# Will this change to a Trainium2 kernel pass its check?

The kernel runs 3 model parts in a row (wan, longf, mobilellm) on the 8 cores of one Trainium2 chip. It is written with Tile and Bass and kept as a source tree under src/, which a build step joins into one file. The check builds it, runs it in the instruction-level simulator with the race detector on, and compares the outputs with a reference. The source before the change passes.

## The change

~~~diff
--- a/src/common/attend.py
+++ b/src/common/attend.py
@@ -1,4 +1,4 @@
-from src.common.base import ACT, ALU, AX
+from src.common.base import ACT, ALU, AX, EXP_SET
 from src.common.warm import warm
 class Unit:
     def __init__(self, q, keys, values, out, store, scale=None, masks=()):
@@ -98,6 +98,7 @@
             self.freed[bank] = u.store(self.s.dve)
     def run(self):
         last = len(self.units) - 1
+        self.s.act.engine.preload_act_table_set(EXP_SET)
         for n in range(last + 4):
             for m in ([n] if self.wide else [0, 1] if n == 0 else [n + 1]):
                 if m <= last:
@@ -116,6 +117,8 @@
                 self.turn(n - 2)
             if 0 <= n - 3 <= last:
                 self.mix(n - 3)
+                if not self.wide:
+                    warm(self.kit, self.s, 3 + (n - 3) % 2, 1)
     def finish(self, *read):
         kit, s = self.kit, self.s
         s.finish(s.dve, kit.sb["att_stat"], kit.sb["diag"], *kit.ps, kit.sb["ident"], kit.sb["prob_t"])
--- a/src/longf/attention.py
+++ b/src/longf/attention.py
@@ -9,6 +9,7 @@
     with section(kit, "longf projections") as s:
         pe, dve, act = s.pe, s.dve, s.act
         w = s.weights("l_qkv")
+        pad(s, dve, sb["l_mix_all"])
         for f in range(C.KT):
             tokens = dve.did(nc.vector.tensor_copy(sb["l_xt"][:, f, :, :], token_major(sb["l_x"][:])[:, f, :, :]))
         for half in range(2):
@@ -54,8 +55,7 @@
     sb = kit.sb
     with scatter(kit, [(sb["l_mix_all"][:, 0:8 * OWN].rearrange("p (r u) -> p r u", u=OWN), sb["l_mix"][:])], "R p (S u) -> S p R u"):
         with section(kit, "longf attention") as s:
-            pad(s, s.dve, sb["l_mix_all"])
-            pipe = Attend(kit, s, [unit(kit, s, n) for n in range(2 * C.TILES)], False, lambda n: 5 + n // 2 % 2, [(7, 4)] * 3)
+            pipe = Attend(kit, s, [unit(kit, s, n) for n in range(2 * C.TILES)], False, lambda n: 5 + n // 2 % 2, [(7, 3)] * 2)
             pipe.run()
             pipe.finish(sb["l_q"], sb["l_k"], sb["l_v"], sb["upper"], sb["lower"])
             s.finish(s.dve, sb["l_mix"])
--- a/src/longf/config.py
+++ b/src/longf/config.py
@@ -12,7 +12,7 @@
     ("l_xs", [128, KT, OWN], BF, "w_down", "l_in"), ("l_x", [128, 8, KT, OWN], BF, "w_down", "l_qkv"), ("l_xt", [128, KT, 8, OWN], BF, "l_qkv", "l_qkv"),
     ("l_res", [OWN, D], BF, "w_down", "l_o"),
     ("l_q", [128, T], BF, "l_qkv", "l_attn"), ("l_k", [128, T], BF, "l_qkv", "l_attn"), ("l_v", [128, TILES, 128], BF, "l_qkv", "l_attn"),
-    ("l_stat", [128, 32], F32, "l_qkv", "m_o"), ("l_mix", [128, T], BF, "l_attn", "l_o"), ("l_mix_all", [128, 8 * OWN + 48], BF, "l_attn", "l_o"),
+    ("l_stat", [128, 32], F32, "l_qkv", "m_o"), ("l_mix", [128, T], BF, "l_attn", "l_o"), ("l_mix_all", [128, 8 * OWN + 48], BF, "l_qkv", "l_o"),
     ("l_z", [OWN, D], F32, "l_o", "l_down"), ("l_x1", [OWN, D], F32, "l_o", "l_down"), ("l_x1b", [OWN, D], BF, "l_o", "l_o"),
     *((f"l_x1t{j}", [128, 3, OWN], BF, "l_o", "l_up") for j in range(2)), ("l_hid", [128, HT * OWN + 48], BF, "l_up", "l_down"),
     ("y1", [OWN, D], BF, "l_down", "m_o"), ("l_sq", [OWN, D], BF, "l_down", "l_down"),
--- a/src/mobilellm/attention.py
+++ b/src/mobilellm/attention.py
@@ -23,6 +23,7 @@
     with section(kit, "mobilellm projections") as s:
         pe, dve, act = s.pe, s.dve, s.act
         warm(kit, s, 7, 24)
+        pad(s, dve, sb["m_mix_all"])
         copied = []
         for f in range(6):
             line, dst, src = (dve, act)[f % 2], sb["m_xt"][:, f, :, :], token_major(sb["m_yt"][:])[:, f, :, :]
@@ -83,9 +84,8 @@
     dst = sb["m_mix_all"][:, 0:16 * OWN].rearrange("p (a r u) -> p a r u", a=2, u=OWN)
     with scatter(kit, [(dst, sb["m_mix"][:])], "R p a (S u) -> S p a R u"):
         with section(kit, "mobilellm attention") as s:
-            pad(s, s.dve, sb["m_mix_all"])
             bank = lambda n: 7 if n % 3 == 2 else 5 + n // 3 % 2
-            pipe = Attend(kit, s, [unit(kit, n) for n in range(12)], False, bank, [(6, 4)] * 3)
+            pipe = Attend(kit, s, [unit(kit, n) for n in range(12)], False, bank, [(6, 3)] * 2)
             pipe.run()
             pipe.finish(sb["m_qa"], sb["m_qb"], sb["m_k"], sb["m_v"], sb["lower"])
             s.finish(s.dve, sb["m_mix"])
--- a/src/mobilellm/config.py
+++ b/src/mobilellm/config.py
@@ -14,7 +14,7 @@
     ("m_ra", [128, 2, 256], BF, "m_qkv", "m_qkv"), ("m_rb", [128, 2, 256], BF, "m_qkv", "m_qkv"), ("m_rot", [128, 4, 6, 64], BF, "m_qkv", "m_qkv"),
     ("m_qa", [128, T], BF, "m_qkv", "m_attn"), ("m_qb", [64, T], BF, "m_qkv", "m_attn"), ("m_k", [128, T], BF, "m_qkv", "m_attn"),
     ("m_v", [128, 4, 64], BF, "m_qkv", "m_attn"),
-    ("m_mix", [128, 2, 640], BF, "l_up", "m_o"), ("m_mix_all", [128, 16 * OWN + 48], BF, "m_attn", "m_o"),
+    ("m_mix", [128, 2, 640], BF, "l_up", "m_o"), ("m_mix_all", [128, 16 * OWN + 48], BF, "m_qkv", "m_o"),
     ("m_x1", [OWN, D], F32, "m_o", "m_out"), ("m_sq", [OWN, D], BF, "m_o", "m_o"), ("m_h", [OWN, D], BF, "m_o", "m_o"), ("m_hs", [128, KT, OWN], BF, "m_o", "m_up"),
     ("m_ht", [128, 8, KT, OWN], BF, "m_o", "m_up"), ("m_sg", [128, 3, T], BF, "m_up", "m_up"), ("m_hid", [128, 3, T], BF, "m_up", "m_down"),
     *((f"m_part{j}", [128, 8, 3, OWN], BF, "m_down", "m_out") for j in range(3)), *((f"m_part_all{j}", [128, 24 * OWN + 48], BF, "m_down", "m_out") for j in range(3)),
--- a/src/schedule.py
+++ b/src/schedule.py
@@ -41,8 +41,8 @@
     norm.rope_tables(kit)
     qkv.queries(kit)
     qkv.keys(kit)
+    mod.second(kit)
     qkv.values(kit)
-    mod.second(kit)
     qkv.turned_keys(kit)
     qkv.turned_queries(kit)
     late_loads(kit)
--- a/src/wan/config.py
+++ b/src/wan/config.py
@@ -60,7 +60,7 @@
     w_a, w_b = (ins["wan_w_mod"][:, ds(kit.pid_sp % 2 * n + at, n)] for at, n in ((0, D), (3072, 2 * D)))
     first = [block(f"w_mod_a{k // 2}", rows(w_a, k, n), (n, D)) for k, n in ((0, 2), (2, 1))]
     rest = [block(f"w_mod_b{k}", rows(w_b, k, 1), (1, 2 * D)) for k in range(3)]
-    out += first + grouped("q") + grouped("k") + grouped("ck") + grouped("v") + grouped("cv") + rest
+    out += first + grouped("q") + grouped("k") + grouped("ck") + rest + grouped("v") + grouped("cv")
     w_o = ins["wan_w_o"][:, :].rearrange("(g h p) c -> p g h c", h=3, p=128)
     out += [block(f"w_o{i}", w_o[:, i % 2 * 2:i % 2 * 2 + 2, i // 2, :], (2, D)) for i in range(6)]
     for name in ("cq", "co"):
~~~

## Review

The diff moves mod.second before qkv.values in src/schedule.py, adds preload_act_table_set and a warm call in Attend.run, and starts the two mix_all tiles earlier. First src/common/attend.py: which PSUM banks does Attend use, and what does the list of pairs passed last to Attend mean?

~~~text
$ cat -n src/common/attend.py | sed -n '1,80p'
1	from src.common.base import ACT, ALU, AX
2	from src.common.warm import warm
3	class Unit:
4	    def __init__(self, q, keys, values, out, store, scale=None, masks=()):
5	        self.q, self.keys, self.values, self.out, self.store, self.scale, self.masks = q, keys, values, out, store, scale, masks
6	        self.width = sum(k.shape[1] for k in keys)
7	class Attend:
8	    def __init__(self, kit, s, units, wide, out_bank, heat=(), upto=None):
9	        self.upto = upto
10	        self.kit, self.s, self.units, self.wide, self.out_bank, self.heat = kit, s, units, wide, out_bank, heat
11	        self.scored, self.topped, self.exped, self.ready, self.turned, self.emptied, self.mixed = ({} for _ in range(7))
12	        self.freed = {}
13	    def scores_at(self, n):
14	        return self.kit.pair(n % 2) if self.wide else self.kit.bank(n % 3)
15	    def turned_at(self, n):
16	        return self.kit.pair(2) if self.wide else self.kit.bank(3 + n % 2)
17	    def scores(self, n):
18	        pe, u = self.s.pe, self.units[n]
19	        back = 2 if self.wide else 3
20	        if n >= back:
21	            pe.after(self.s.act, self.exped[n - back])
22	        p, at = self.scores_at(n), 0
23	        for k in u.keys:
24	            width = k.shape[1]
25	            masks = [(b, m) for b, m in u.masks if at <= 128 * b < at + width]
26	            last = pe.engine.matmul(p[:, at:at + width], lhsT=u.q, rhs=k, start=True, stop=not masks)
27	            for j, (b, m) in enumerate(masks):
28	                last = pe.engine.matmul(p[:, 128 * b:128 * b + 128], lhsT=self.kit.sb["ident"][:], rhs=self.kit.sb[m][:], start=False, stop=j == len(masks) - 1)
29	            at += width
30	        self.scored[n] = pe.did(last)
31	    def column(self, n, j):
32	        return self.kit.sb["att_stat"][:, 4 * (n % 4) + j:4 * (n % 4) + j + 1]
33	    def top(self, n):
34	        dve, u = self.s.dve, self.units[n]
35	        dve.after(self.s.pe, self.scored[n])
36	        if n >= 4:
37	            dve.after(self.s.act, self.exped[n - 4])
38	        self.topped[n] = dve.did(dve.engine.tensor_reduce(out=self.column(n, 0), in_=self.scores_at(n)[:, 0:u.width], axis=AX.X, op=ALU.max, negate=True))
39	        if u.scale is not None:
40	            dve.after(dve)
41	            self.topped[n] = dve.did(dve.engine.tensor_tensor(out=self.column(n, 0), in0=self.column(n, 0), in1=u.scale, op=ALU.mult))
42	    def exp(self, n):
43	        act, u = self.s.act, self.units[n]
44	        act.after(self.s.dve, self.topped[n])
45	        if n >= 3:
46	            act.after(self.s.pe, self.turned[n - 3])
47	        if n >= 4:
48	            act.after(self.s.dve, self.ready[n - 4])
49	        scale = 1.0 if u.scale is None else u.scale
50	        self.exped[n] = act.did(act.engine.activation(self.prob(n), self.scores_at(n)[:, 0:u.width], ACT.Exp, scale=scale, bias=self.column(n, 0), accum_out=self.column(n, 1)))
51	    def prob(self, n):
52	        return self.kit.sb["prob"][:, n % 3, 0:self.units[n].width]
53	    def diagonal(self, n):
54	        dve = self.s.dve
55	        dve.after(self.s.act, self.exped[n])
56	        if n >= 3:
57	            dve.after(self.s.pe, self.turned[n - 3])
58	        dve.did(dve.engine.reciprocal(out=self.column(n, 2), in_=self.column(n, 1)))
59	        dve.after(dve)
60	        diag = self.kit.sb["diag"][:, n % 3, :]
61	        self.ready[n] = dve.did(dve.engine.tensor_scalar(out=diag, in0=self.kit.sb["ident"][:], scalar1=self.column(n, 2), scalar2=None, op0=ALU.mult))
62	    def turn(self, n):
63	        pe, act, dve, u = self.s.pe, self.s.act, self.s.dve, self.units[n]
64	        pe.after(dve, self.ready[n])
65	        back = 1 if self.wide else 2
66	        if n >= back:
67	            for line, count in self.emptied[n - back]:
68	                pe.after(line, count)
69	        t, prob, ends = self.turned_at(n), self.prob(n), {}
70	        for b in range(u.width // 128):
71	            last = pe.engine.matmul(t[:, b * 128:(b + 1) * 128], lhsT=prob[:, b * 128:(b + 1) * 128], rhs=self.kit.sb["diag"][:, n % 3, :], start=True, stop=True)
72	            if b == 3:
73	                ends[512] = pe.did(last)
74	        ends[u.width] = self.turned[n] = ends.get(u.width) or pe.did(last)
75	        out = self.kit.sb["prob_t"][:, n % 3, 0:u.width]
76	        split = [(act, 0, 512), (dve, 512, 1024)] if self.wide and n % 2 else [(act, 0, u.width)]
77	        self.emptied[n] = []
78	        for line, lo, hi in split:
79	            if n >= 3:
80	                line.after(pe, self.mixed[n - 3])
~~~

Printed lines 13 to 17 give narrow units score banks 0 to 2 and turned banks 3 and 4, and waits stand between lines 20 and 80; the pairs passed as heat are only stored so far. The new warm writes bank 3 + (n - 3) % 2 after mix(n - 3). From this file's cut at line 80: does mix wait for emptied before that warm, and how is heat used?

~~~text
$ cat -n src/common/attend.py | sed -n '80,130p'
80	                line.after(pe, self.mixed[n - 3])
81	            line.after(pe, ends[hi])
82	            copy = line.engine.activation(out[:, lo:hi], t[:, lo:hi], ACT.Copy) if line is act else line.engine.tensor_copy(out[:, lo:hi], t[:, lo:hi])
83	            self.emptied[n].append((line, line.did(copy)))
84	    def mix(self, n):
85	        pe, u = self.s.pe, self.units[n]
86	        bank = self.out_bank(n)
87	        if bank in self.freed:
88	            pe.after(self.s.dve, self.freed[bank])
89	        for line, count in self.emptied[n]:
90	            pe.after(line, count)
91	        blocks = len(u.values)
92	        for b, v in enumerate(u.values):
93	            rhs = self.kit.sb["prob_t"][:, n % 3, b * 128:(b + 1) * 128]
94	            last = pe.engine.matmul(u.out, lhsT=v, rhs=rhs, start=b == 0, stop=b == blocks - 1)
95	        self.mixed[n] = pe.did(last)
96	        if u.store:
97	            self.s.dve.after(pe, self.mixed[n])
98	            self.freed[bank] = u.store(self.s.dve)
99	    def run(self):
100	        last = len(self.units) - 1
101	        for n in range(last + 4):
102	            for m in ([n] if self.wide else [0, 1] if n == 0 else [n + 1]):
103	                if m <= last:
104	                    self.scores(m)
105	            if n == 0:
106	                self.s.refill(self.s.pe, self.scored[0], self.upto)
107	            if n < len(self.heat):
108	                warm(self.kit, self.s, *self.heat[n])
109	            if 0 <= n - 1 <= last:
110	                self.exp(n - 1)
111	            if 0 <= n - 2 <= last:
112	                self.diagonal(n - 2)
113	            if n <= last:
114	                self.top(n)
115	            if 0 <= n - 2 <= last:
116	                self.turn(n - 2)
117	            if 0 <= n - 3 <= last:
118	                self.mix(n - 3)
119	    def finish(self, *read):
120	        kit, s = self.kit, self.s
121	        s.finish(s.dve, kit.sb["att_stat"], kit.sb["diag"], *kit.ps, kit.sb["ident"], kit.sb["prob_t"])
122	        s.finish(s.act, kit.sb["prob"], kit.sb["prob_t"], *kit.ps)
123	        s.finish(s.pe, kit.sb["prob"], kit.sb["ident"], kit.sb["prob_t"], kit.sb["heat"], *read)
~~~

Printed lines 89 and 90 make PE wait for emptied(n - 3) in mix, ahead of the new warm on that unit's bank, and line 108 hands heat pairs to warm. The diff's EXP_SET, warm, pad and Attend come next: where does each stand across src, and which other Attend users are narrow?

~~~text
$ grep -rnE 'EXP_SET|preload_act_table|def warm|def pad|Attend\(|warm\(|"heat"|pad\(|mod\.second|mod\.first|mix_all' src
src/wan/norm.py:1:from src.common.base import ACT, ALU, EXP_SET
src/wan/norm.py:33:            nc.scalar.preload_act_table_set(EXP_SET)
src/wan/norm.py:34:            warm(kit, s, 2, 8)
src/wan/norm.py:40:            mod.first(kit, s)
src/wan/norm.py:47:            s.finish(s.pe, sb["heat"], kit.ps[1])
src/wan/norm.py:74:        warm(kit, s, 4, 8)
src/wan/norm.py:85:        s.finish(pe, sb["x_half0"], sb["x_half1"], sb["ident"], sb["ident_f"], sb["mod_a_rows"], sb["heat"], kit.ps[2])
src/wan/cross.py:83:        warm(kit, s, 4, 8)
src/wan/cross.py:92:        warm(kit, s, 7, 3)
src/wan/cross.py:96:        warm(kit, s, 6, 3)
src/wan/cross.py:101:        s.finish(s.pe, sb["memkv_all"], sb["p2"], sb["p2_t"], sb["heat"], *(sb[f"q2_t{c}"] for c in range(3)))
src/wan/config.py:43:    *((f"mix{h}", [128, 8, 64], BF, "w_attn", "w_mix") for h in range(3)), *((f"mix_all{h}", [128, 8, 64], BF, "w_attn", "w_o") for h in range(3)),
src/wan/output.py:7:    return kit.sb[f"mix_all{k % 3}"][:, 2 * (k // 3):2 * (k // 3) + 2, :]
src/wan/output.py:28:        s.finish(pe, *(sb[f"mix_all{h}"] for h in range(3)), sb["brow"], sb["ones_sq"], sb["x1_b"], sb["ident"])
src/wan/cross_output.py:15:            warm(kit, s, 6, 12)
src/wan/cross_output.py:47:            s.finish(pe, *(sb[f"cmix{c}"] for c in range(3)), sb["brow"], sb["ones_sq"], sb["x2_h"], sb["ident"], sb["heat"])
src/wan/attention.py:22:    with scatter(kit, [(sb[f"mix_all{h}"][:], sb[f"mix{h}"][:]) for h in range(C.HEADS)], "R p S j -> S p R j"):
src/wan/attention.py:24:            pipe = Attend(kit, s, [unit(kit, s, n) for n in range(C.HEADS * C.TILES)], True, lambda n: 6 + n % 2, HEAT)
src/mobilellm/config.py:17:    ("m_mix", [128, 2, 640], BF, "l_up", "m_o"), ("m_mix_all", [128, 16 * OWN + 48], BF, "m_attn", "m_o"),
src/mobilellm/rows.py:1:from src.common.base import ACT, ALU, AX, EXP_SET
src/mobilellm/rows.py:16:            nc.scalar.preload_act_table_set(EXP_SET)
src/mobilellm/rows.py:17:            warm(kit, s, 6, 16)
src/mobilellm/rows.py:24:                last = nc.tensor.matmul(banks[c], lhsT=wide_block(sb["m_mix_all"], (8 * a + r) * OWN, rows), rhs=views[r][0:rows, a, cut(c)], start=r == 0 and a == 0, stop=r == 5 and a == 1)
src/mobilellm/rows.py:29:            warm(kit, s, 6, 16)
src/mobilellm/rows.py:44:            s.finish(pe, sb["m_mix_all"], sb["m_h"], sb["ident"], sb["heat"], kit.ps[3])
src/mobilellm/rows.py:50:        warm(kit, s, 4, 20)
src/mobilellm/rows.py:69:        s.finish(pe, sb["heat"], kit.ps[2], sb["ident"], sb["m_wffn"], sb["m_ht"])
src/mobilellm/rows.py:78:                pad(s, s.pool, sb[f"m_part_all{j}"])
src/mobilellm/attention.py:25:        warm(kit, s, 7, 24)
src/mobilellm/attention.py:67:        s.finish(pe, sb["m_xt"], sb["m_wqkv"], sb["m_rot"], sb["ident"], sb["heat"], kit.ps[3])
src/mobilellm/attention.py:83:    dst = sb["m_mix_all"][:, 0:16 * OWN].rearrange("p (a r u) -> p a r u", a=2, u=OWN)
src/mobilellm/attention.py:86:            pad(s, s.dve, sb["m_mix_all"])
src/mobilellm/attention.py:88:            pipe = Attend(kit, s, [unit(kit, n) for n in range(12)], False, bank, [(6, 4)] * 3)
src/schedule.py:4:from src.common.base import EXP_SET, POOL, Kit
src/schedule.py:45:    mod.second(kit)
src/schedule.py:65:    nc.scalar.preload_act_table_set(EXP_SET)
src/schedule.py:84:    nc.scalar.preload_act_table_set(EXP_SET)
src/common/warm.py:1:def warm(kit, s, bank, count):
src/common/warm.py:3:        kit.nc.tensor.matmul(kit.bank(bank), lhsT=kit.sb["ident"][:], rhs=kit.sb["heat"][:], start=True, stop=True)
src/common/base.py:9:EXP_SET = "natural_log_exp_and_others"
(60 lines in all)
~~~

Printed warm.py line 3 is a bare PE matmul and no longf or pad definition line was in the 40 printed of 60; of the narrow users this listing shows mobilellm line 88 with heat in bank 6, and the diff shows longf's with heat in bank 7. Schedule line 45 calls mod.second in the hunk that moves it. In src/wan/mod.py: what tiles, banks and weight blocks does second touch?

~~~text
$ cat -n src/wan/mod.py | sed -n '1,60p'
1	from src.common.base import ACT, ALU, BF
2	from src.common.exchange import gather
3	from src.common.lines import section
4	from src.wan import config as C
5	def load(kit, s):
6	    sb, ins, act = kit.sb, kit.ins, kit.nc.scalar
7	    s.load("load_a", sb["cond_row"], [(sb["cond_row"][:], ins["wan_cond"][:, :])], act)
8	    rows, blocks = sb["vec_rows"], lambda x: x.rearrange("(a b) -> a b", b=128)
9	    s.load("load_a", rows, [
10	        (rows[0:72, :], blocks(ins["wan_b_mod"][:])), (rows[72:89, :], blocks(ins["wan_b_up"][0:2176])),
11	        (rows[89:90, :], blocks(ins["wan_b_up"][2112:2240])),
12	    ], act)
13	def partial(kit, s, names, per, blocks, psum):
14	    views = [s.weights(n) for n in names]
15	    for b in range(blocks):
16	        for k in range(3):
17	            w = views[k // per][:, k % per, b * 128:b * 128 + 128]
18	            last = kit.nc.tensor.matmul(psum[:, b:b + 1], lhsT=w, rhs=kit.sb["cond"][:, k:k + 1], start=k == 0, stop=k == 2)
19	    s.pe.did(last)
20	    for n in names:
21	        s.drop(n, hold=True)
22	def rows_out(kit, s, cols, psum, rows, psum_out):
23	    nc = kit.nc
24	    s.dve.after(s.pe)
25	    s.dve.did(nc.vector.tensor_copy(cols, psum))
26	    s.pe.after(s.dve)
27	    s.pe.did(nc.tensor.transpose(psum_out, cols, kit.sb["ident_f"][:]))
28	    s.dve.after(s.pe)
29	    s.dve.did(nc.vector.tensor_copy(rows, psum_out))
30	def add_up(kit, s, rows, psum):
31	    n = rows.shape[0]
32	    for t in range(2):
33	        for g in range(4):
34	            out = psum[:, n * t:n * t + n]
35	            last = kit.nc.tensor.matmul(out, lhsT=rows[:, 2 * g + t, :], rhs=kit.sb["ident_f"][0:n, 0:n], start=g == 0, stop=g == 3)
36	    return s.pe.did(last)
37	def vectors(kit, s):
38	    nc, sb, (pe, dve, act) = kit.nc, kit.sb, (s.pe, s.dve, s.act)
39	    cond, vecs = kit.bank(7)[:, 0:3], kit.bank16(6)[:, 0:90]
40	    for k in range(3):
41	        last = nc.tensor.matmul(cond[:, k:k + 1], lhsT=sb["cond_row"][0:1, k * 128:k * 128 + 128], rhs=sb["ones_sq"][0:1, 0:1], start=True, stop=True)
42	    act.after(pe, pe.did(last))
43	    act.did(nc.scalar.activation(sb["cond"][:], cond, ACT.Silu))
44	    s.finish(act, kit.ps[3])
45	    pe.did(nc.tensor.transpose(vecs, sb["vec_rows"][:, :], sb["ident"][0:90, 0:90]))
46	    dve.after(pe)
47	    dve.did(nc.vector.tensor_copy(sb["vecs"][:], vecs))
48	    s.finish(dve, sb["vecs"], kit.ps[3])
49	    pe.after(act)
50	    s.finish(pe, sb["cond_row"], sb["vec_rows"], sb["ident"], sb["ones_sq"])
51	def first(kit, s):
52	    sb = kit.sb
53	    cols, rows = kit.bank(5)[:, 0:12], kit.bank(4)[0:12, 0:128]
54	    partial(kit, s, ["w_mod_a0", "w_mod_a1"], 2, 12, cols)
55	    rows_out(kit, s, sb["mod_a"][:], cols, sb["mod_a_row"][:], rows)
56	    s.finish(s.dve, sb["mod_a"], sb["mod_a_row"], kit.ps[2])
57	    s.finish(s.pe, sb["cond"], sb["ident_f"])
58	def spread_first(kit):
59	    return gather(kit, [(kit.sb["mod_a_rows"][:], kit.sb["mod_a_row"][:])], "R p f -> S p R f")
60	def apply_first(kit, s, psum):
~~~

Printed lines 13 to 21 show partial taking weights by name and dropping each with hold=True; second lies below line 60 and is not yet seen. The config hunk reorders the blocks that s.weights and s.drop consume, so next src/common/stream.py: do weights and drops require the stream's order, and what does hold defer?

~~~text
$ cat -n src/common/stream.py | sed -n '1,80p'
1	from src.common.arena import RING_SLOTS, SLOT_BYTES
2	class Load:
3	    def __init__(self, name, shape, parts):
4	        size = 2
5	        for d in shape:
6	            size *= d
7	        assert size <= SLOT_BYTES, (name, size)
8	        self.name, self.shape, self.parts = name, shape, parts
9	PIECE = 512
10	WHOLE = 1537
11	def pieces(dst, src):
12	    n = dst.shape[-1]
13	    parts = -(-n // PIECE)
14	    if parts == 1 or n % parts or n >= WHOLE:
15	        return [(dst, src)]
16	    size = n // parts
17	    at = (slice(None),) * (len(dst.shape) - 1)
18	    return [(dst[(*at, slice(i * size, (i + 1) * size))], src[(*at, slice(i * size, (i + 1) * size))]) for i in range(parts)]
19	def block(name, src, shape):
20	    return Load(name, shape, lambda view: [(view, src)])
21	class Stream:
22	    def __init__(self, kit, loads):
23	        self.nc, self.slots, self.loads = kit.nc, kit.sb.ring, loads
24	        self.at = {load.name: i for i, load in enumerate(loads)}
25	        assert len(self.at) == len(loads)
26	        self.issued, self.released = 0, 0
27	        self.sems = [kit.tc.alloc_semaphore(f"slot{i}") for i in range(RING_SLOTS)]
28	    def view(self, i):
29	        load = self.loads[i]
30	        n = 1
31	        for d in load.shape:
32	            n *= d
33	        flat = self.slots[i % RING_SLOTS][:, 0:n]
34	        dims = " ".join(f"d{j}" for j in range(len(load.shape)))
35	        return flat.rearrange(f"p ({dims}) -> p {dims}", **{f"d{j}": d for j, d in enumerate(load.shape)})
36	    def issue(self, count=0):
37	        i = self.issued
38	        for dst, src in (piece for pair in self.loads[i].parts(self.view(i)) for piece in pieces(*pair)):
39	            self.nc.sync.dma_start(out=dst, in_=src).then_inc(self.sems[i % RING_SLOTS], 16)
40	            count += 16
41	        self.issued += 1
42	        return count
43	    def slot(self, name):
44	        return self.at[name] % RING_SLOTS
45	    def free(self, upto):
46	        ready = self.issued < min(self.at[upto] if upto else len(self.loads), self.released + RING_SLOTS)
47	        return self.issued % RING_SLOTS if ready else None
48	    def release(self, name):
49	        assert self.at[name] == self.released, (name, self.loads[self.released].name)
50	        self.released += 1
51	    def get(self, name):
52	        i = self.at[name]
53	        assert self.released <= i < self.issued, (name, i, self.released, self.issued)
54	        return self.view(i)
~~~

Printed stream.py lines 48 to 53 assert stream order when a block is released and residency when it is taken, line 46 limits issue by ring slots, and line 27 gives one semaphore per slot; hold is not in these lines. section, s.weights and s.drop come, by mod.py line 3, from src/common/lines.py: when is a held slot refilled, which counts wait, and what do after, did and finish set?

~~~text
$ cat -n src/common/lines.py | sed -n '1,80p'
1	from contextlib import contextmanager
2	class Line:
3	    def __init__(self, engine, sem):
4	        self.engine, self.sem, self.n = engine, sem, 0
5	    def did(self, inst, by=1):
6	        inst.then_inc(self.sem, by)
7	        self.n += by
8	        return self.n
9	    def after(self, line, n=None):
10	        self.engine.wait_ge(line.sem, line.n if n is None else n)
11	class Section:
12	    def __init__(self, kit):
13	        nc, sem = kit.nc, kit.sems
14	        self.kit, self.done, self.loaded, self.read, self.groups = kit, {}, {}, {}, {}
15	        self.pe, self.dve, self.act = Line(nc.tensor, sem["pe"]), Line(nc.vector, sem["dve"]), Line(nc.scalar, sem["act"])
16	        self.pool, self.sp = Line(nc.gpsimd, sem["pool"]), Line(nc.sync, sem["sp"])
17	    def finish(self, line, *tensors, n=None):
18	        self.done.setdefault((line.sem, line.n if n is None else n), []).extend(t[:] for t in tensors)
19	    def load(self, group, tensor, parts, engine=None):
20	        engine = engine or self.kit.nc.sync
21	        sem = self.kit.sems[group]
22	        entry = self.groups.setdefault(group, [sem, 0, []])
23	        for dst, src in parts:
24	            engine.dma_start(out=dst, in_=src).then_inc(sem, 16)
25	            entry[1] += 16
26	        entry[2].append(tensor)
27	    def weights(self, name, line=None):
28	        stream = self.kit.stream
29	        slot = stream.slot(name)
30	        if slot in self.loaded:
31	            (line or self.pe).engine.wait_ge(stream.sems[slot], self.loaded[slot])
32	        return stream.get(name)
33	    def drop(self, name, line=None, n=None, hold=False):
34	        stream, line = self.kit.stream, line or self.pe
35	        self.read[stream.slot(name)] = (line, line.n if n is None else n)
36	        stream.release(name)
37	        if not hold:
38	            self.refill()
39	    def refill(self, line=None, n=None, upto=None):
40	        stream = self.kit.stream
41	        if line:
42	            self.sp.after(line, n)
43	        while (slot := stream.free(upto)) is not None:
44	            if slot in self.read:
45	                self.sp.after(*self.read[slot])
46	            self.loaded[slot] = stream.issue(self.loaded.get(slot, 0))
47	    def prefetch(self, count):
48	        stream = self.kit.stream
49	        for _ in range(count):
50	            slot = stream.free(None)
51	            self.loaded[slot] = stream.issue()
52	    def keep(self, *names):
53	        stream = self.kit.stream
54	        for name in names:
55	            self.read[stream.slot(name)] = (self.pe, self.pe.n)
56	    def close(self):
57	        stream = self.kit.stream
58	        for slot, (line, n) in self.read.items():
59	            if slot not in self.loaded:
60	                self.finish(line, stream.slots[slot], n=n)
61	        for line in (self.pe, self.dve, self.act, self.pool, self.sp):
62	            if line.n:
63	                self.done.setdefault((line.sem, line.n), [])
64	        for sem, n, tensors in self.groups.values():
65	            self.done.setdefault((sem, n), []).extend(t[:] for t in tensors)
66	        for slot, n in self.loaded.items():
67	            self.done.setdefault((stream.sems[slot], n), []).append(stream.slots[slot][:])
68	@contextmanager
69	def section(kit, name):
70	    s = Section(kit)
71	    with kit.tc.tile_critical(name=name, done=s.done):
72	        yield s
73	        s.close()
~~~

Printed lines.py lines 20 to 71 make slot waits per section and leave a held slot's refill to a later refill call, with done semaphores handed to tile_critical. Open hazards: tiles of second placed later in the arena, PSUM shared with keys or values, slot order, early mix_all. From the schedule hunk in src/schedule.py: what calls stand around second and its consumer, and what sets the tile lifetimes?

~~~text
$ cat -n src/schedule.py | sed -n '1,80p'
1	from contextlib import ExitStack
2	from src.common import consts
3	from src.common.arena import Arena
4	from src.common.base import EXP_SET, POOL, Kit
5	from src.common.exchange import collect, on_rank0
6	from src.common.lines import section
7	from src.common.stream import Stream
8	from src.longf import attention as l_attention, config as longf, enter as l_enter, rows as l_rows
9	from src.mobilellm import attention as m_attention, config as mobilellm, enter as m_enter, rows as m_rows
10	from src.wan import attention as w_attention, bias as w_bias, config as wan, cross, cross_output, ffn, mod, norm, output, qkv, query
11	from src.wan.tokens import own, rows_of
12	FIRST, LAST = wan.STAGES[0], mobilellm.STAGES[-1]
13	GROUPS_OF_LOADS = ("load_a", "load_x0", "load_x1", "load_b", "load_c", "load_d", "load_e", "load_f", "load_g", "load_h")
14	def join_loads(first, second, third):
15	    at = [load.name for load in second].index("l_down0")
16	    return first + second[:at] + third[:1] + second[at:] + third[1:]
17	def begin(kit):
18	    sb, sync, pool = kit.sb, kit.nc.sync, kit.nc.gpsimd
19	    with section(kit, "loads") as s:
20	        mod.load(kit, s)
21	        norm.load(kit, s, 0, sync, kit.pid_sp)
22	        s.prefetch(2)
23	        norm.load(kit, s, 1, sync, kit.pid_sp)
24	        s.load("load_b", sb["mem"], [(sb["mem"][:], kit.ins["wan_mem"][:, :])], sync)
25	        norm.load_rope(kit, s, pool, kit.pid_pool)
26	def small_loads(kit):
27	    with section(kit, "small loads") as s:
28	        w_bias.load(kit, s, kit.nc.scalar)
29	        consts.load(kit, s, kit.nc.scalar, kit.pid_act)
30	def late_loads(kit):
31	    with section(kit, "late loads") as s:
32	        w_bias.load_late(kit, s, kit.nc.scalar)
33	        s.load("load_e", kit.sb["x_own"], own(kit.sb["x_own"], kit.ins["wan_x"], kit.pid_act), kit.nc.scalar)
34	def wan_layer(kit):
35	    nc = kit.nc
36	    consts.build(kit)
37	    begin(kit)
38	    small_loads(kit)
39	    norm.measure(kit)
40	    norm.run(kit)
41	    norm.rope_tables(kit)
42	    qkv.queries(kit)
43	    qkv.keys(kit)
44	    qkv.values(kit)
45	    mod.second(kit)
46	    qkv.turned_keys(kit)
47	    qkv.turned_queries(kit)
48	    late_loads(kit)
49	    mod.spread(kit)
50	    w_attention.run(kit)
51	    output.run(kit)
52	    query.run(kit)
53	    cross.run(kit)
54	    cross_output.run(kit)
55	    with section(kit, "longf loads") as s:
56	        l_enter.load(kit, s, nc.scalar)
57	    ffn.up(kit)
58	    ffn.send(kit, 0)
59	    ffn.keep_own(kit, 0)
60	    l_enter.vectors(kit)
61	    l_enter.hand_over(kit)
62	    ffn.send(kit, 1)
63	def longf_layer(kit):
64	    nc, sb = kit.nc, kit.sb
65	    nc.scalar.preload_act_table_set(EXP_SET)
66	    l_attention.project(kit)
67	    l_attention.attend(kit)
68	    ffn.keep_own(kit, 1, ("l_qkv",))
69	    with section(kit, "mobilellm loads") as s:
70	        m_enter.load(kit, s, nc.scalar)
71	    l_rows.output(kit)
72	    halves = [sb["y0_lo"], sb["y0_hi"]]
73	    y0 = nc.dram_tensor("y0_whole", list(kit.outs[0].shape), wan.BF)
74	    with collect(kit, [y0[:, :]], lambda r: [rows_of(y0, halves, r)]):
75	        m_enter.tables(kit)
76	    store_whole(kit, 0, y0, rows_of(y0, halves, 0))
77	    l_rows.up(kit)
78	    m_enter.fold_attention(kit)
79	    with m_enter.spread(kit):
80	        l_rows.down(kit)
~~~

Printed schedule lines 42 to 49 put second after values and spread four calls later; line 3 takes Arena from src/common/arena.py, so stage placement is decided there. From mod.py's cut at line 60: what tiles, PSUM banks, rows and finishes does second use?

~~~text
$ cat -n src/wan/mod.py | sed -n '58,110p'
58	def spread_first(kit):
59	    return gather(kit, [(kit.sb["mod_a_rows"][:], kit.sb["mod_a_row"][:])], "R p f -> S p R f")
60	def apply_first(kit, s, psum):
61	    nc, sb = kit.nc, kit.sb
62	    add_up(kit, s, sb["mod_a_rows"], psum)
63	    s.dve.after(s.pe)
64	    s.dve.did(nc.vector.tensor_tensor(out=sb["mod"][:, 0:24], in0=psum, in1=sb["vecs"][:, 0:24], op=ALU.add))
65	    s.dve.after(s.dve)
66	    return s.dve.did(nc.vector.tensor_scalar(out=sb["mod"][:, 12:24], in0=sb["mod"][:, 12:24], scalar1=1.0, scalar2=None, op0=ALU.add))
67	def second(kit):
68	    nc, sb = kit.nc, kit.sb
69	    with gather(kit, [(sb["mod_b_rows"][:], sb["mod_b_row"][:])], "R p f -> S p R f"):
70	        with section(kit, "wan modulation b") as s:
71	            cols, rows = kit.bank(7)[:, 0:24], kit.bank(6)[0:24, 0:128]
72	            partial(kit, s, ["w_mod_b0", "w_mod_b1", "w_mod_b2"], 1, 24, cols)
73	            rows_out(kit, s, sb["mod_b"][:], cols, sb["mod_b_row"][:], rows)
74	            s.finish(s.dve, sb["mod_b"], sb["mod_b_row"], kit.ps[3])
75	            s.finish(s.pe, sb["cond"], sb["ident_f"])
76	def spread(kit):
77	    nc, sb = kit.nc, kit.sb
78	    with section(kit, "wan modulation spread") as s:
79	        pe, dve = s.pe, s.dve
80	        psum = kit.bank(7)[:, 0:48]
81	        add_up(kit, s, sb["mod_b_rows"], psum)
82	        dve.after(pe)
83	        dve.did(nc.vector.tensor_tensor(out=sb["mod"][:, 24:72], in0=psum, in1=sb["vecs"][:, 24:72], op=ALU.add))
84	        pe.after(dve)
85	        for a, at in enumerate((24, 60)):
86	            p = kit.bank(6 - a)[0:12, 0:128]
87	            pe.did(nc.tensor.transpose(p, sb["mod"][:, at:at + 12], sb["ident_f"][:]))
88	            dve.after(pe)
89	            dve.did(nc.vector.tensor_copy(sb["gate_rows"][:, a, :], p))
90	        dve.did(nc.vector.tensor_scalar(out=sb["mod"][:, 48:60], in0=sb["mod"][:, 48:60], scalar1=1.0, scalar2=None, op0=ALU.add))
91	        s.finish(dve, sb["mod"], sb["gate_rows"], sb["vecs"], kit.ps[2], kit.ps[3])
92	        s.finish(pe, sb["ident_f"], sb["mod_b_rows"])
93	    line = nc.dram_tensor("wan_gates", [2, C.D], BF)
94	    nc.sync.dma_start(out=line[:, :].rearrange("a (b f) -> b a f", f=128), in_=sb["gate_rows"][:])
95	    for a, name in enumerate(("gate2", "gate5")):
96	        nc.sync.dma_start(out=sb[name][:], in_=line[a, :].partition_broadcast(128))
~~~

Printed mod.py lines 71 to 75 show second using banks 6 and 7, with its last DVE finish covering mod_b, mod_b_row and ps[3], and no refill after its three held drops. Now the neighbour named in the schedule hunk, src/wan/qkv.py: in what order do keys and values take and drop blocks, does values need more resident blocks than the held slots leave, and which banks do they finish?

~~~text
$ cat -n src/wan/qkv.py | sed -n '1,80p'
1	from src.common.base import ACT, ALU
2	from src.common.exchange import gather, swap
3	from src.common.lines import section
4	from src.common.norms import rsqrt
5	from src.wan import config as C, memkv
6	from src.wan.bias import bias_row
7	QUERIES, KEYS = 0, 1
8	def project(kit, s, name, i, psum):
9	    w = [s.weights(f"w_{name}{j}") for j in range(2)] if i == 0 else [kit.stream.get(f"w_{name}{j}") for j in range(2)]
10	    bias_row(kit, psum, f"b_{name}")
11	    for k in range(C.KT):
12	        h = kit.sb[f"h_t{i // 2}"][:, k, i % 2 * 128:i % 2 * 128 + 128]
13	        last = kit.nc.tensor.matmul(psum, lhsT=h, rhs=w[k // 6][:, k % 6, :], start=False, stop=k == C.KT - 1)
14	    n = s.pe.did(last)
15	    if i == C.TILES - 1:
16	        s.drop(f"w_{name}0", hold=name == "v")
17	        s.drop(f"w_{name}1", hold=name == "v")
18	    return n
19	def rotate(kit, s, which, i, psum, gain):
20	    nc, sb, dve, act = kit.nc, kit.sb, s.dve, s.act
21	    at = 4 * which + i
22	    act.after(s.pe)
23	    act.after(act)
24	    act.did(nc.scalar.activation(sb["square"][:, 0:C.G], psum, ACT.Square, accum_out=sb["ssq"][:, at:at + 1]))
25	    dve.after(act)
26	    raw = sb["raw"][:, i % 2, :]
27	    free = dve.did(nc.vector.tensor_tensor(out=raw, in0=psum, in1=sb[gain][:], op=ALU.mult))
28	    pairs = lambda x: x.rearrange("p (h f a) -> p h f a", h=3, a=2)
29	    cos = sb["cos2"][:, i, :, :].unsqueeze(1).to_broadcast([128, 3, 64, 2])
30	    dve.after(dve)
31	    a, b = sb["rope_a"][:, i % 2, :], sb["rope_b"][:, i % 2, :]
32	    dve.did(nc.vector.tensor_tensor(out=pairs(a), in0=pairs(raw), in1=cos, op=ALU.mult))
33	    for x in range(2):
34	        sin = sb["sin2"][:, i, :, x].unsqueeze(1).to_broadcast([128, 3, 64])
35	        dve.did(nc.vector.tensor_tensor(out=pairs(b)[:, :, :, x], in0=pairs(raw)[:, :, :, 1 - x], in1=sin, op=ALU.mult))
36	    dve.after(dve)
37	    dve.did(nc.vector.tensor_tensor(out=sb["rot"][:, which, i, :], in0=a, in1=b, op=ALU.add))
38	    return free
39	def rotated(kit, s, name, which, gain):
40	    sb, free = kit.sb, {}
41	    for i in range(C.TILES):
42	        p = kit.bank(2 * which + i % 2)[:, 0:C.G]
43	        if i >= 2:
44	            s.pe.after(s.dve, free[i - 2])
45	        project(kit, s, name, i, p)
46	        free[i] = rotate(kit, s, which, i, p, gain)
47	    s.finish(s.pe, sb["h_t0"], sb["h_t1"], sb["ones_sq"], sb["brow_g"])
48	    s.finish(s.act, sb["square"], sb["ssq"])
49	    s.finish(s.dve, sb["raw"], sb["rope_a"], sb["rope_b"], sb["rot"], sb[gain], sb["cos2"], sb["sin2"], kit.ps[which])
50	def queries(kit):
51	    with section(kit, "wan queries") as s:
52	        rotated(kit, s, "q", QUERIES, "g_q")
53	def keys(kit):
54	    nc, sb = kit.nc, kit.sb
55	    with gather(kit, [(sb["sum_rows"][:], sb["sum_row"][:])], "R p f -> S (R p) f"):
56	        with section(kit, "wan keys") as s:
57	            rotated(kit, s, "k", KEYS, "g_k")
58	            memkv.turn_memory(kit, s)
59	            memkv.keys(kit, s, kit.bank(7)[:, 0:C.G])
60	            p = kit.bank(0)[0:9, 0:128]
61	            s.pe.after(s.act)
62	            s.pe.did(nc.tensor.transpose(p, sb["ssq"][:], sb["ident_f"][:]))
63	            s.dve.after(s.pe)
64	            s.dve.did(nc.vector.tensor_copy(sb["sum_row"][:], p))
65	            s.finish(s.dve, sb["sum_row"], kit.ps[0])
66	            s.finish(s.pe, sb["ssq"], sb["ident_f"], sb["ident"])
67	def values(kit):
68	    nc, sb = kit.nc, kit.sb
69	    with section(kit, "wan values") as s:
70	        free = {}
71	        for i in range(C.TILES):
72	            p = kit.bank(4 + i % 2)[:, 0:C.G]
73	            if i >= 2:
74	                s.pe.after(s.act, free[i - 2])
75	            s.act.after(s.pe, project(kit, s, "v", i, p))
76	            free[i] = s.act.did(nc.scalar.activation(sb["v_own"][:, i, :], p, ACT.Copy))
77	        s.finish(s.act, sb["v_own"], kit.ps[2])
78	        memkv.values(kit, s, kit.bank(6)[:, 0:C.G])
79	        s.finish(s.act, sb["memkv"], kit.ps[3])
80	        s.finish(s.pe, sb["h_t0"], sb["h_t1"], sb["ones_sq"], sb["brow_g"], sb["mem_t"])
~~~

Printed qkv.py lines 16, 17 and 72 to 79 hold the v drops and use banks 4 to 6, each section ending with finishes; the printed lines of keys name banks 2, 3, 7 and 0. So second would run between sections finishing ps[3]. Still open from stream.py line 53: are cv blocks resident? What are RING_SLOTS, grouped, memkv's drops, pad and the stages of mod_b, cond and the mix tiles?

~~~text
$ grep -rnE 'RING_SLOTS =|SLOT_BYTES =|def pad|line\.did\(line\.engine\.memset|def grouped|STAGES = |s\.(weights|drop)\(.*w_c|\("(mod_b|mod_b_row|mod_b_rows|mod_a_rows?|cond)",|f"w_\{name\}|def wide_block|\("(heat|ident|y0_hi|l_xt|m_xt|sum_rows?)",|l_mix_all"|m_mix_all"' src
src/wan/config.py:16:STAGES = ["w_mod", "w_ln", "w_qkv", "w_attn", "w_mix", "w_o", "w_cq", "w_cross", "w_co", "w_up", "w_down", "w_out"]
src/wan/config.py:18:    ("cond_row", [1, 384], BF, "w_mod", "w_mod"), ("cond", [128, 3], BF, "w_mod", "w_attn"),
src/wan/config.py:20:    ("mod_a", [128, 12], F32, "w_mod", "w_mod"), ("mod_a_row", [12, 128], F32, "w_mod", "w_ln"), ("mod_a_rows", [12, 8, 128], F32, "w_mod", "w_ln"),
src/wan/config.py:21:    ("mod_b", [128, 24], F32, "w_qkv", "w_qkv"), ("mod_b_row", [24, 128], F32, "w_qkv", "w_attn"), ("mod_b_rows", [24, 8, 128], F32, "w_qkv", "w_attn"),
src/wan/config.py:35:    ("ssq", [128, 9], F32, "w_qkv", "w_qkv"), ("sum_row", [9, 128], F32, "w_qkv", "w_qkv"), ("sum_rows", [72, 128], F32, "w_qkv", "w_qkv"),
src/wan/config.py:57:    def grouped(name):
src/wan/config.py:59:        return [block(f"w_{name}{i}", rows(w, 6 * i, 6), (6, G)) for i in range(2)]
src/wan/config.py:67:        out += [block(f"w_{name}{i}", rows(ins[f"wan_w_{name}"], 2 * i, 2), (2, D)) for i in range(6)]
src/wan/wide.py:8:            views[j // 2] = s.weights(f"w_{name}{j // 2}")
src/wan/wide.py:20:            s.drop(f"w_{name}{j // 2}", hold=hold)
src/wan/wide.py:27:        s.drop(f"w_{name}{i}", hold=hold)
src/wan/memkv.py:8:        w = s.weights(f"w_{name}{i}")
src/wan/memkv.py:12:        s.drop(f"w_{name}{i}", hold=name == "cv")
src/wan/qkv.py:9:    w = [s.weights(f"w_{name}{j}") for j in range(2)] if i == 0 else [kit.stream.get(f"w_{name}{j}") for j in range(2)]
src/wan/qkv.py:16:        s.drop(f"w_{name}0", hold=name == "v")
src/wan/qkv.py:17:        s.drop(f"w_{name}1", hold=name == "v")
src/mobilellm/config.py:7:STAGES = ["m_in", "m_qkv", "m_attn", "m_o", "m_up", "m_down", "m_out"]
src/mobilellm/config.py:13:    ("m_xt", [128, 6, 8, OWN], BF, "m_qkv", "m_qkv"),
src/mobilellm/config.py:17:    ("m_mix", [128, 2, 640], BF, "l_up", "m_o"), ("m_mix_all", [128, 16 * OWN + 48], BF, "m_attn", "m_o"),
src/mobilellm/rows.py:24:                last = nc.tensor.matmul(banks[c], lhsT=wide_block(sb["m_mix_all"], (8 * a + r) * OWN, rows), rhs=views[r][0:rows, a, cut(c)], start=r == 0 and a == 0, stop=r == 5 and a == 1)
src/mobilellm/rows.py:44:            s.finish(pe, sb["m_mix_all"], sb["m_h"], sb["ident"], sb["heat"], kit.ps[3])
src/mobilellm/attention.py:83:    dst = sb["m_mix_all"][:, 0:16 * OWN].rearrange("p (a r u) -> p a r u", a=2, u=OWN)
src/mobilellm/attention.py:86:            pad(s, s.dve, sb["m_mix_all"])
src/common/arena.py:3:RING_SLOTS, SLOT_BYTES = 18, 6144
src/common/rows.py:17:def wide_block(src, at, rows=128):
src/common/rows.py:19:def pad(s, line, tensor):
src/common/rows.py:20:    n = line.did(line.engine.memset(tensor[:, tensor.shape[1] - 48:], 0.0))
src/common/consts.py:5:    ("ident", [128, 128], BF), ("ident_f", [128, 128], F32), ("ones_sq", [128, 128], BF),
src/common/consts.py:6:    ("eps6", [128, 1], F32), ("eps5", [128, 1], F32), ("pick", [72, 9], F32), ("heat", [128, 512], BF), ("lower", [128, 128], BF), ("upper", [128, 128], BF),
src/common/consts.py:20:        fills = (("heat", 0.5), ("ident", 1.0), ("ident_f", 1.0), ("lower", 0.0), ("upper", 0.0), ("ones_sq", 1.0), ("eps6", 1e-6), ("eps5", 1e-5))
src/common/consts.py:22:        for name, op, sign, fill in (("ident", ALU.is_equal, 1, 0.0), ("ident_f", ALU.is_equal, 1, 0.0), ("lower", ALU.is_ge, 1, NEG), ("upper", ALU.is_ge, -1, NEG)):
src/longf/config.py:6:STAGES = ["l_in", "l_qkv", "l_attn", "l_o", "l_up", "l_down", "l_out"]
src/longf/config.py:12:    ("l_xs", [128, KT, OWN], BF, "w_down", "l_in"), ("l_x", [128, 8, KT, OWN], BF, "w_down", "l_qkv"), ("l_xt", [128, KT, 8, OWN], BF, "l_qkv", "l_qkv"),
src/longf/config.py:15:    ("l_stat", [128, 32], F32, "l_qkv", "m_o"), ("l_mix", [128, T], BF, "l_attn", "l_o"), ("l_mix_all", [128, 8 * OWN + 48], BF, "l_attn", "l_o"),
src/longf/rows.py:46:                last = nc.tensor.matmul(banks[c], lhsT=wide_block(sb["l_mix_all"], OWN * r, rows), rhs=views[r // 4][0:rows, r % 4, 384 * c:384 * c + 384], start=False, stop=r == 7)
src/longf/rows.py:57:        s.finish(pe, sb["l_mix_all"], sb["l_x1b"], sb["ident"], sb["ones_sq"], sb["l_brow"], sb["heat"], kit.ps[2])
src/longf/attention.py:55:    with scatter(kit, [(sb["l_mix_all"][:, 0:8 * OWN].rearrange("p (r u) -> p r u", u=OWN), sb["l_mix"][:])], "R p (S u) -> S p R u"):
src/longf/attention.py:57:            pad(s, s.dve, sb["l_mix_all"])
~~~

Printed arena.py line 3 gives 18 slots, and memkv.py line 12 holds cv drops: the seven blocks from w_mod_b0 to w_cv1 fit together. mod_b stays in stage w_qkv; common/rows.py line 20 is pad's memset by did. Still open: does any refill limit name a moved block, does pad finish its tile, and is any wait count a literal?

~~~text
$ grep -rnE 'refill\(|prefetch\(|upto=|finish\(line|\.keep\(|after\([^)]*[0-9]\)|collective|w_mod_b|w_(v|cv|ck)[01]|dve\.n\b|, n=n\)' src
src/wan/norm.py:73:                s.finish(line, sb[f"h_t{b}"])
src/wan/norm.py:78:        s.refill(dve, ready, "w_o5")
src/wan/config.py:62:    rest = [block(f"w_mod_b{k}", rows(w_b, k, 1), (1, 2 * D)) for k in range(3)]
src/wan/output.py:13:        s.refill(pe, ends[0])
src/wan/cross_output.py:37:                line.after(pe, pe.did(nc.tensor.transpose(p, sb["x2_h"][:, k * 128:(k + 1) * 128], sb["ident"][:])))
src/wan/cross_output.py:44:                s.finish(line, sb[f"h2{k // 4}"], kit.ps[(3 + k) % 8 // 2])
src/wan/mod.py:72:            partial(kit, s, ["w_mod_b0", "w_mod_b1", "w_mod_b2"], 1, 24, cols)
src/wan/ffn.py:38:                s.refill(pe, n)
src/wan/ffn.py:61:            s.act.after(s.pe, 1)
src/wan/ffn.py:66:                s.finish(line, sb[f"part{half}"], kit.ps[2 * half])
src/wan/ffn.py:68:            s.keep(*(f"w_down{half}_{i}" for i in range(5)))
src/wan/qkv.py:94:        s.finish(line, sb[name], kit.ps[(first_bank + h) // 2])
src/mobilellm/rows.py:92:                s.finish(line, sb[f"m_part{m // 3}"], n=freed[m][1])
src/mobilellm/attention.py:64:            s.finish(line, sb[name], kit.ps[(4 + j) // 2])
src/schedule.py:22:        s.prefetch(2)
src/common/lines.py:38:            self.refill()
src/common/lines.py:39:    def refill(self, line=None, n=None, upto=None):
src/common/lines.py:47:    def prefetch(self, count):
src/common/lines.py:60:                self.finish(line, stream.slots[slot], n=n)
src/common/rows.py:16:        s.finish(line, dst, kit.ps[banks[j] // 2])
src/common/rows.py:21:    s.finish(line, tensor, n=n)
src/common/exchange.py:12:    with kit.tc.collective(replica_groups=GROUPS, shared_outs=outs, sems=sems, stream=f"chip{kit.turn % STREAMS}") as cc:
src/common/exchange.py:24:    with kit.tc.collective(replica_groups=GROUPS, shared_outs=outs, sems=1, alternate_barrier_sems=True, stream="pair") as cc:
src/common/exchange.py:41:    with kit.tc.collective(replica_groups=GROUPS, shared_outs=wholes, sems=len(wholes), alternate_barrier_sems=True, stream=f"rank0-{kit.collected}") as cc:
src/common/attend.py:8:    def __init__(self, kit, s, units, wide, out_bank, heat=(), upto=None):
src/common/attend.py:106:                self.s.refill(self.s.pe, self.scored[0], self.upto)
src/longf/enter.py:45:                s.finish(line, sb["l_xs"], kit.ps[2])
src/longf/attention.py:21:                    s.refill(pe)
src/longf/attention.py:37:        s.keep("l_qkv")
~~~

Printed norm.py line 78 limits refill only at w_o5, pad finishes its tile at rows.py line 21, and the one literal count printed is in ffn.py line 61. Still open: qkv.py line 59 gives bank 7 to memkv.keys without a ps[3] finish in keys, and second now writes bank 7 next. In src/wan/memkv.py: which engine reads bank 7, and is ps[3] finished?

~~~text
$ cat -n src/wan/memkv.py | sed -n '1,50p'
1	from src.common.base import ACT, ALU
2	from src.common.exchange import gather
3	from src.wan import config as C
4	from src.wan.bias import bias_row
5	def project(kit, s, name, psum):
6	    bias_row(kit, psum, f"b_{name}")
7	    for i in range(2):
8	        w = s.weights(f"w_{name}{i}")
9	        for k in range(6):
10	            last = kit.nc.tensor.matmul(psum, lhsT=kit.sb["mem_t"][:, 6 * i + k, :], rhs=w[:, k, :], start=False, stop=i == 1 and k == 5)
11	        s.pe.did(last)
12	        s.drop(f"w_{name}{i}", hold=name == "cv")
13	def turn_memory(kit, s):
14	    nc, sb = kit.nc, kit.sb
15	    for q in range(3):
16	        p = kit.bank16(4 + q)
17	        for j in range(4):
18	            k = 4 * q + j
19	            last = nc.tensor.transpose(p[:, j * 128:(j + 1) * 128], sb["mem"][:, k * 128:(k + 1) * 128], sb["ident"][:])
20	        s.act.after(s.pe, s.pe.did(last))
21	        s.act.did(nc.scalar.activation(sb["mem_t"][:, 4 * q:4 * q + 4, :], p[:, 0:512].rearrange("p (a b) -> p a b", a=4), ACT.Copy))
22	    s.finish(s.pe, sb["mem"])
23	    s.finish(s.act, kit.ps[2], kit.ps[3], sb["mem_t"])
24	def keys(kit, s, psum):
25	    nc, sb = kit.nc, kit.sb
26	    s.pe.after(s.act)
27	    project(kit, s, "ck", psum)
28	    s.act.after(s.pe)
29	    s.act.after(s.act)
30	    n = s.act.did(nc.scalar.activation(sb["square"][:, 0:C.G], psum, ACT.Square, accum_out=sb["ssq"][:, 8:9]))
31	    s.finish(s.act, sb["square"], sb["ssq"])
32	    s.dve.after(s.act, n)
33	    s.dve.did(nc.vector.tensor_tensor(out=sb["mk"][:], in0=psum, in1=sb["g_ck"][:], op=ALU.mult))
34	    s.finish(s.dve, sb["mk"], sb["g_ck"], kit.ps[3])
35	def values(kit, s, psum):
36	    project(kit, s, "cv", psum)
37	    s.act.after(s.pe)
38	    return s.act.did(kit.nc.scalar.activation(kit.sb["memkv"][:, 3:6, :], psum.rearrange("p (a b) -> p a b", a=3), ACT.Copy))
39	def turn(kit, s, psum, diag):
40	    nc, sb = kit.nc, kit.sb
41	    for h in range(3):
42	        last = nc.tensor.matmul(psum[:, h * 128:(h + 1) * 128], lhsT=sb["mk"][:, h * 128:(h + 1) * 128], rhs=diag, start=True, stop=True)
43	    s.pe.did(last)
44	    s.act.after(s.pe)
45	    return s.act.did(nc.scalar.activation(sb["memkv"][:, 0:3, :], psum.rearrange("p (a b) -> p a b", a=3), ACT.Copy))
46	def share(kit):
47	    flat = lambda x, dims: x[:].rearrange(f"{dims} a f -> {dims} (a f)")
48	    return gather(kit, [(flat(kit.sb["memkv_all"], "p r"), flat(kit.sb["memkv"], "p"))], "R p f -> S p R f")
~~~

Printed memkv.py line 34 finishes ps[3] on DVE after the last reader of bank 7, so second moved behind keys has a recorded release of that bank. All named hazards but arena placement for the longer-lived mix tiles have lines read on both sides; arena.py beyond its slot constant was not opened.

## Verdict

1. The change moves second and its three blocks ahead of values, adds warm matmuls and a table preload to Attend, cuts heat, and pads the mix tiles during projections.
2. Stream order: the list and the calls move together, so stream.py line 49 holds. Seven held blocks (3 mod, 2 v, 2 cv) fit 18 slots; norm.py line 78 refills up to w_o5, past them all. Held drops stay recorded at close (lines.py lines 58 to 60).
3. Banks: second writes banks 7 and 6. Keys finish ps[3] at memkv.py line 34; second finishes it at mod.py line 74 before values use bank 6. Tile mod_b starts in w_qkv.
4. The risk that weighs most is warm on bank 3 + (n - 3) % 2. mix(n - 3) first waits for emptied[n - 3] (attend.py lines 89 and 90), so the copy out is over; turn(n - 1) refills the bank later on the same PE. The copy in flight, n - 2, uses the other bank.
5. The final warm follows PE's last counted matmul, so finish does not cover it. Later PE matmuls follow in engine order; the next user of bank 4 was not opened, likely PE.
6. pad counts and finishes its tile (common/rows.py lines 20 and 21).
7. Open: arena placement of l_mix_all and m_mix_all one stage earlier; likely fits, since both are small.

Forecast: passes.

## The check

~~~text
tile_stack_wan_longf_mobilellm.py: 34 modules, 2016 lines
Relative error of output 0 in the simulator: 2.558e-03
Relative error of output 1 in the simulator: 4.765e-03
Relative error of output 2 in the simulator: 6.092e-03
1 passed
~~~

## What the pass rests on

The check passed with three output errors below 7e-03, so the changed kernel is safe in the simulator. The added warm matmul overwrites the bank of turn(n - 3), and its place behind mix(n - 3) was named as its guard. This patch swaps those two in Attend.run: does the race detector report the overwrite against ACT's copy out of that bank?

In the changed Attend.run the new warm has no wait of its own; it is safe because mix(n - 3) stands ahead of it on PE and waits for emptied[n - 3], the count of ACT's copy out of the same bank. With warm ahead of mix, PE has waited only as far as exp(n - 2), which ACT issues before copy n - 3. The warm matmul can then overwrite the turned probabilities while ACT still reads them. The order of mix's own reads is left whole. The failure should be a PSUM write-after-read race between PE and ACT.

~~~diff
--- a/src/common/attend.py
+++ b/src/common/attend.py
@@ -116,9 +116,9 @@
             if 0 <= n - 2 <= last:
                 self.turn(n - 2)
             if 0 <= n - 3 <= last:
-                self.mix(n - 3)
                 if not self.wide:
                     warm(self.kit, self.s, 3 + (n - 3) % 2, 1)
+                self.mix(n - 3)
     def finish(self, *read):
         kit, s = self.kit, self.s
         s.finish(s.dve, kit.sb["att_stat"], kit.sb["diag"], *kit.ps, kit.sb["ident"], kit.sb["prob_t"])
~~~

Data race: the build should succeed and the run should stop with RaceCondition on PSUM bank 3 or 4, the PE matmul of warm against ACT's copy in turn, likely first in the longf attention section.

~~~text
tile_stack_wan_longf_mobilellm.py: 34 modules, 2016 lines
E   concourse.bass_interp.WorkerRaceCondition: Worker process crashed during simulation: 1 (exit code 1), 2 (exit code 1), 3 (exit code 1), 4 (exit code 1), 5 (exit code 1), 6 (exit code 1), 7 (exit code 1), 8 (exit code 1)
E   Worker 1 raised bass_rust.PsumBankConflict: PSUM bank conflict (core 0): PE WRITE(ps1) and the earlier Activation READ(ps1) both use PSUM bank 3, partitions 0-31, and nothing orders them: the earlier instruction is Activation instruction #164 and engine PE is only synchronized with Activation instructions through #163. Two engines may not access one 2048-byte PSUM bank within the same 32-partition quadrant at the same time, reads included and whether or not their bytes overlap (here partitions 0-127 on Activation and 0-127 on PE): the bank is one single-ported RAM per partition and the hardware does not arbitrate. On trn2 the NEFF runs to completion and NRT reports TRAINIUM_NC_ERROR_TYPE_PSUM_COLLISION (NRT_EXEC_COMPLETED_WITH_ERR, code 1004), a colliding read can return corrupted data and a colliding Activation or DVE write is mostly dropped; measured for every pairing of a PE write, an Activation read or write and a DVE read or write in one block, clean across quadrants and across banks. Order the two with a semaphore wait, or put them on different banks. (neuron-cc's scheduler
E   Prior Instruction I-4139 : ACT Activation wait:S[pe]>=219 out=[dt.bfloat16@timed_kernel/prob_t_122_set:[[3072, 128], [1, 256]]] in=[dt.float32@ps1_set+512:[[1024, 128], [1, 256]], 0, 1, 0] func=ActivationFunctionType.Copy  update:S[act]++1 layer=timed_kernel
E   Current Instruction I-4157 :  PE Matmult out=[dt.float32@ps1_set+512:[[1024, 128], [1, 512]]] in=[dt.bfloat16@timed_kernel/heat_112_set:[[512, 128], [1, 512]], dt.bfloat16@timed_kernel/ident_114_set:[[128, 128], [1, 128]]] start_tensor_calc=True stop_tensor_calc=True tile_size=(128, 128) tile_position=(0, 0)  layer=timed_kernel
E   Prior READ AP: PhysicalAccessPattern(ap=[[1024, 128], [1, 256]], offset=512, dtype=dt.float32, dynamic_ap_info=None, memref='ps1', memsetref='ps1_set', shape_register=None, bass_ap=None)
E   Current WRITE AP: PhysicalAccessPattern(ap=[[1024, 128], [1, 512]], offset=512, dtype=dt.float32, dynamic_ap_info=None, memref='ps1', memsetref='ps1_set', shape_register=None, bass_ap=None)
E   Prior Instruction Traceback:
E     File "test_sim_stack_wan_longf_mobilellm.py", line 1161, in test_tile_stack_wan_longf_mobilellm
E       _rtest()
E     File "test_sim_stack_wan_longf_mobilellm.py", line 867, in test_tile_stack_wan_longf_mobilellm
E       _ret = tile_stack_wan_longf_mobilellm_kernel(tc, ins, outs)
E     File "src/main.py:7, in tile_stack_wan_longf_mobilellm_kernel
E       schedule__run(tc, ins, outs)
E     File "src/schedule.py:115, in schedule__run
E       schedule__longf_layer(kit)
E     File "src/schedule.py:67, in schedule__longf_layer
E       longf_attention__attend(kit)
E     File "src/longf/attention.py:59, in longf_attention__attend
E       pipe.run()
E     File "src/common/attend.py:117, in run
E       self.turn(n - 2)
E     File "src/common/attend.py:82, in turn
E       copy = line.engine.activation(out[:, lo:hi], t[:, lo:hi], common_base__ACT.Copy) if line is act else line.engine.tensor_copy(out[:, lo:hi], t[:, lo:hi])
E   Current Instruction Traceback:
E     File "test_sim_stack_wan_longf_mobilellm.py", line 1161, in test_tile_stack_wan_longf_mobilellm
E       _rtest()
E     File "test_sim_stack_wan_longf_mobilellm.py", line 867, in test_tile_stack_wan_longf_mobilellm
E       _ret = tile_stack_wan_longf_mobilellm_kernel(tc, ins, outs)
E     File "src/main.py:7, in tile_stack_wan_longf_mobilellm_kernel
E       schedule__run(tc, ins, outs)
E     File "src/schedule.py:115, in schedule__run
E       schedule__longf_layer(kit)
E     File "src/schedule.py:67, in schedule__longf_layer
E       longf_attention__attend(kit)
E     File "src/longf/attention.py:59, in longf_attention__attend
E       pipe.run()
E     File "src/common/attend.py:120, in run
E       common_warm__warm(self.kit, self.s, 3 + (n - 3) % 2, 1)
E     File "src/common/warm.py:3, in common_warm__warm
E       kit.nc.tensor.matmul(kit.bank(bank), lhsT=kit.sb["ident"][:], rhs=kit.sb["heat"][:], start=True, stop=True)
E   (The other workers' errors are in this exception's `raised`, and on stderr.)
1 failed
~~~

## Why

In src/common/attend.py the added warm matmul has no wait of its own and writes PSUM bank 3 + (n - 3) % 2, which ACT's copy in turn(n - 3) reads. In the version that passed it stands behind mix(n - 3), where PE waits for emptied[n - 3], that copy's count on the act semaphore. With only these two swapped, the run failed in longf attention with PsumBankConflict: PE wrote bank 3 while synchronized with Activation only through #163, and the copy was #164. The runs do not isolate the moved modulation blocks, the table preload, the shorter heat or the earlier pads.

To carry away: in the narrow Attend pipeline, PE writes to a turned bank placed behind PE's wait for ACT's last copy out of that bank held, and a warm matmul placed ahead of that wait failed.

Read before the verdict: src/common/attend.py:1-80, src/common/attend.py:80-130, src/wan/mod.py:1-60, src/common/stream.py:1-80, src/common/lines.py:1-80, src/schedule.py:1-80, src/wan/mod.py:58-110, src/wan/qkv.py:1-80, src/wan/memkv.py:1-50.
